# Will this change to a Trainium2 kernel pass its check?

The kernel runs 3 model parts in a row (gptneo, difft, gpt2xl) on the 8 cores of one Trainium2 chip. It is written with Tile and Bass and kept as a source tree under src/, which a build step joins into one file. The check builds it, runs it in the instruction-level simulator with the race detector on, and compares the outputs with a reference. The source before the change passes.

## The change

~~~diff
--- a/src/gptneo/ffn.py
+++ b/src/gptneo/ffn.py
@@ -8,25 +8,30 @@
 UP = M // 2
 def hidden(k, g):
     return (k.m.hid0, k.m.hid1, k.m.hid2)[g]
-def up(k, at, n, g, j):
-    m, s, pe, act = k.m, k.s, k.pe, k.act
+def up(k, at, n, g, j, i):
+    if i == 0:
+        at["up", g] = n
+        n += 1
+    m, s, pe, act, slot = k.m, k.s, k.pe, k.act, at["up", g]
     h = hT(k, g)
     nt = len(GROUPS[g])
     w = nt * 128
-    b = n % G
-    if j == 0:
+    b = slot % G
+    if i == 0 and j == 0:
         pe.wait_ge(getattr(s, f"ag_h{g}"), 16)
-    if g == 0 and j == 0:
-        landed(pe, k, J["up0"])
-        landed(pe, k, J["up1"])
-    pe.wait_ge(s.gfree[b], n // G)
-    for i in range(2):
-        col = (2 * j + i) * 128
-        out = k.bank[b][:, i * w : i * w + w].rearrange("p (r t) -> p r t", r=8)
-        for c in range(C):
-            last = pe.matmul(out, m.up[:, c, col : col + 128], h[:, :, c, :], start=c == 0, stop=c == C - 1)
+        if g == 0:
+            landed(pe, k, J["up0"])
+            landed(pe, k, J["up1"])
+    if i == 0:
+        pe.wait_ge(s.gfree[b], slot // G)
+    col = (2 * j + i) * 128
+    out = k.bank[b][:, i * w : i * w + w].rearrange("p (r t) -> p r t", r=8)
+    for c in range(C):
+        last = pe.matmul(out, m.up[:, c, col : col + 128], h[:, :, c, :], start=c == 0, stop=c == C - 1)
+    if i == 0:
+        return n
     last.then_inc(s.gfull[b], 1)
-    act.wait_ge(s.gfull[b], n // G + 1)
+    act.wait_ge(s.gfull[b], slot // G + 1)
     for i in range(2):
         c = 2 * j + i
         last = act.activation(
@@ -35,8 +40,7 @@
             func=ACT.Gelu_apprx_tanh, bias=m.vc1[:, B_UP + c : B_UP + c + 1],
         )
     last.then_inc(s.gfree[b], 1)
-    at["up", g] = n
-    return n + 1
+    return n
 def down(k, at, n, x, u):
     m, s, pe = k.m, k.s, k.pe
     i, cb = u // 4, u % 4
--- a/src/schedule.py
+++ b/src/schedule.py
@@ -69,12 +69,13 @@
         n = go(k, at, n, *steps)
     return n
 def feed(k, at, n):
-    up, down = (lambda g, j: (ffn.up, g, j)), (lambda g, u: (ffn.down, g, u))
+    half, down = (lambda g, j, i: (ffn.up, g, j, i)), (lambda g, u: (ffn.down, g, u))
+    up = lambda g, *js: [half(g, j, i) for j in js for i in range(2)]
     n = go(
-        k, at, n, (attn.scores, 4), up(0, 0), (attn.weights, 4), (exchange.attn_fold, 1), (attn.mix, 4), (exchange.attn_centre, 1), (oproj.tile, 4),
-        (load, lambda k, end: dplan.attention_loads(k, end) + xplan.query_loads(k, end), ("o", 4)), (exchange.attn_norm, 1, True), up(0, 1), up(0, 2),
-        (exchange.attn_fold, 2), up(0, 3), (exchange.attn_centre, 2), up(1, 0), (exchange.attn_norm, 2, True),
-        *(up(1, j) for j in range(1, 4)), *(up(2, j) for j in range(4)),
+        k, at, n, (attn.scores, 4), *up(0, 0), (attn.weights, 4), (attn.mix, 4), half(0, 1, 0), (exchange.attn_fold, 1), (oproj.tile, 4),
+        (load, lambda k, end: dplan.attention_loads(k, end) + xplan.query_loads(k, end), ("o", 4)), (exchange.attn_centre, 1), half(0, 1, 1),
+        (exchange.attn_norm, 1, True), *up(0, 2), (exchange.attn_fold, 2), half(0, 3, 0), (exchange.attn_centre, 2), half(0, 3, 1),
+        (exchange.attn_norm, 2, True), *up(1, *range(4)), *up(2, *range(4)),
         (load, dplan.gate_loads, ("up", 2)),
     )
     q, kk = 0, 1
@@ -90,8 +91,8 @@
     up, down = (lambda g, c: (dffn.up, g, c)), (lambda g, u: (dffn.down, g, u))
     n = go(
         k, at, n, (dqkv.heads, 1, q), (dqkv.heads, 1, kk), (dqkv.turn, 1, q), (dqkv.values, 1), (neo_out.last,), (dex.attn_fold, 0), (dqkv.turn, 1, kk),
-        (dqkv.heads, 2, q), (rows.prepare, 0, k.m.y0T[:], E["d3"]), (dattn.scores, 1), (dex.attn_norm, 0, False), (rows.publish, 0, k.m.y0T[:]),
-        (dattn.weights, 1), (dattn.turn, 1),
+        (dqkv.heads, 2, q), (rows.prepare, 0, k.m.y0T[:], E["d3"]), (dattn.scores, 1), (dattn.weights, 1), (dattn.turn, 1),
+        (dex.attn_norm, 0, False), (rows.publish, 0, k.m.y0T[:]),
         (dqkv.heads, 2, kk), (dattn.scores, 2), (dattn.mix, 1), (dqkv.turn, 2, q), (dqkv.values, 2), (load, xplan.first_keys, ("dv", 2)),
         (dattn.weights, 2), (dattn.out, 1), (doproj.tile, 1), (dattn.turn, 2), (dqkv.turn, 2, kk), (dattn.mix, 2), up(0, 0), (dattn.out, 2),
         (doproj.tile, 2), up(0, 1), (own.fetch,), (dattn.scores, 3), up(0, 2), up(0, 3), (dattn.weights, 3), (dattn.turn, 3), down(0, 0),
@@ -104,12 +105,11 @@
         (load, xplan.up_load), up(1, 2), up(1, 3), (xattn.mix,), (load, xplan.down_loads), down(1, 0), down(1, 1), down(1, 2),
         (xblocks.oproj,), *(down(1, u) for u in range(3, 6)), (xex.attn_out,), up(2, 0), (rows.arrived, 0), (dex.fold_out, 1), up(2, 1), up(2, 2),
         (rows.prepare, 1, k.m.y1T[:, :, :48], E["e1"]), (rows.publish, 1, k.m.y1T[:, :, :48]), up(2, 3), (xblocks.up,), *(down(2, u) for u in range(3)),
-        (rows.arrived, 1),
     )
 def gpt2xl(k, at, n):
     last, y2 = k.m.y1T[:, :, 48:], k.m.y2T[:]
     go(
-        k, at, n, (xblocks.down,), (dex.fold_out, 2), (rows.prepare, 2, last, E["e2"]), (rows.publish, 2, last), (xex.fold_out,),
+        k, at, n, (xblocks.down,), (rows.arrived, 1), (dex.fold_out, 2), (rows.prepare, 2, last, E["e2"]), (rows.publish, 2, last), (xex.fold_out,),
         (rows.prepare, 3, y2, E["x1"]), (rows.publish, 3, y2), (rows.arrived, 2), (rows.arrived, 3),
     )
 
~~~

## Review

The diff splits the ffn.up step into two halves and reorders feed, the dex.attn_norm and rows.arrived steps in src/schedule.py. How do go, load and the slot number n pass from step to step?

~~~text
$ cat -n src/schedule.py | sed -n '1,80p'
1	from src import layout, sections
2	from src.common import consts, own, rows, stream
3	from src.common.ctx import G
4	from src.difft import attn as dattn
5	from src.difft import exchange as dex
6	from src.difft import ffn as dffn
7	from src.difft import oproj as doproj
8	from src.difft import plan as dplan
9	from src.difft import prep as dprep
10	from src.difft import qkv as dqkv
11	from src.gpt2xl import attn as xattn
12	from src.gpt2xl import blocks as xblocks
13	from src.gpt2xl import enter as xenter
14	from src.gpt2xl import exchange as xex
15	from src.gpt2xl import keys as xkeys
16	from src.gpt2xl import plan as xplan
17	from src.gpt2xl import qkv as xqkv
18	from src.gptneo import attn, exchange, ffn, norm_in, oproj, own_in, plan, qkv
19	from src.gptneo import config as neo
20	from src.gptneo import out as neo_out
21	from src.loads import J
22	from src.order import E
23	def run(k):
24	    layout.take(k)
25	    with sections.section(k):
26	        at = {}
27	        n = front(k, at)
28	        n = feed(k, at, n)
29	        n = difft(k, at, n)
30	        gpt2xl(k, at, n)
31	        sections.finish(k)
32	    sections.store(k)
33	def go(k, at, n, *steps):
34	    for step, *args in steps:
35	        after = step(k, at, n, *args)
36	        n = n if after is None else after
37	    return n
38	def load(k, at, n, make, *slots):
39	    stream.issue(k, J, make(k, *([(k.s.gfull[at[j] % G], at[j] // G + 1)] for j in slots)))
40	def front(k, at):
41	    first, rest = plan.loads(k, consts.loads(k))
42	    stream.issue(k, J, first)
43	    k.pid = k.sp.partition_id()
44	    stream.issue(k, J, rest(dplan.small(k) + xplan.small(k)))
45	    k.act.preload_act_table_set(own.TABLE)
46	    consts.fill(k)
47	    n = go(k, at, 0, (norm_in.stats, 0))
48	    consts.build(k)
49	    n = go(k, at, n, (norm_in.scale, 0), (norm_in.turn, 0, 0), (norm_in.turn, 0, 1))
50	    for t in range(neo.T):
51	        steps = [
52	            (norm_in.stats, t + 1), (qkv.queries, t), (attn.scores, t - 1), (norm_in.scale, t + 1), (qkv.keys, t), (norm_in.turn, t + 1, 0),
53	            (attn.weights, t - 1), (qkv.values, t), (attn.mix, t - 1), (norm_in.turn, t + 1, 1), (oproj.tile, t - 1),
54	        ]
55	        steps = [s for s in steps if 0 <= s[1] < neo.T]
56	        if t == 2:
57	            steps += [(consts.vectors, i) for i in range(5)]
58	        if t == 3:
59	            steps.insert(2, (consts.settle,))
60	            steps.insert(4, (own_in.load, 0))
61	            steps.insert(8, (own_in.load, 1))
62	            steps.insert(11, (exchange.attn_fold, 0))
63	            steps.append((exchange.attn_centre, 0))
64	        if t == 4:
65	            steps = [
66	                (qkv.queries, 4), (exchange.attn_norm, 0, False), (qkv.keys, 4), (attn.scores, 3), (qkv.values, 4), (attn.weights, 3), (attn.mix, 3),
67	                (oproj.tile, 3),
68	            ]
69	        n = go(k, at, n, *steps)
70	    return n
71	def feed(k, at, n):
72	    up, down = (lambda g, j: (ffn.up, g, j)), (lambda g, u: (ffn.down, g, u))
73	    n = go(
74	        k, at, n, (attn.scores, 4), up(0, 0), (attn.weights, 4), (exchange.attn_fold, 1), (attn.mix, 4), (exchange.attn_centre, 1), (oproj.tile, 4),
75	        (load, lambda k, end: dplan.attention_loads(k, end) + xplan.query_loads(k, end), ("o", 4)), (exchange.attn_norm, 1, True), up(0, 1), up(0, 2),
76	        (exchange.attn_fold, 2), up(0, 3), (exchange.attn_centre, 2), up(1, 0), (exchange.attn_norm, 2, True),
77	        *(up(1, j) for j in range(1, 4)), *(up(2, j) for j in range(4)),
78	        (load, dplan.gate_loads, ("up", 2)),
79	    )
80	    q, kk = 0, 1
~~~

The schedule showed n threaded through go, load waiting on gfull at a recorded slot, and attn_fold, oproj.tile and attn_centre now falling between half(0, 1, 0) and half(0, 1, 1). G is imported from common.ctx there. How many banks does G count?

~~~text
$ cat -n src/common/ctx.py | sed -n '1,60p'
1	import types
2	from concourse import mybir
3	BF16, F32 = mybir.dt.bfloat16, mybir.dt.float32
4	ACT = mybir.ActivationFunctionType
5	ALU = mybir.AluOpType
6	AX = mybir.AxisListType
7	ALL = ("core_a", "core_b", "hbm")
8	CORES = 8
9	G = 4
10	EPS = 1e-05
11	class Ctx:
12	    def __init__(self, tc, ins, outs):
13	        self.tc, self.nc, self.ins, self.outs = tc, tc.nc, ins, outs
14	        self.pe, self.act, self.dve = self.nc.tensor, self.nc.scalar, self.nc.vector
15	        self.pool, self.sp = self.nc.gpsimd, self.nc.sync
16	        self.m, self.s = types.SimpleNamespace(), types.SimpleNamespace()
17	        self.bank, self.placed = [], []
~~~

The changed order places oproj.tile for tile 4 between the two halves of the up step. How many slots of the bank ring does oproj.tile take, which banks does it wait on, and what does it signal?

~~~text
$ cat -n src/gptneo/oproj.py | sed -n '1,60p'
1	from src.common import exchange, rows
2	from src.common.ctx import G
3	from src.common.stream import landed
4	from src.gptneo.config import GROUP_OF, GROUPS, H
5	from src.gptneo.exchange import send
6	from src.loads import J
7	from src.order import E
8	def tile(k, at, n, t):
9	    m, s, pe = k.m, k.s, k.pe
10	    g, nmix = GROUP_OF[t], at["mix", t]
11	    part = exchange.buffer(k, E[f"o{g}"])[0][:, t - GROUPS[g][0], :]
12	    after = exchange.free(k, E[f"o{g}"])
13	    mix = (m.mix0, m.mix1)[t % 2]
14	    pe.wait_ge(s.gfree[nmix % G], nmix // G + 1)
15	    if t == 0:
16	        landed(pe, k, J["wo"])
17	    for cb in range(4):
18	        b = (n + cb) % G
19	        pe.wait_ge(s.gfree[b], (n + cb) // G)
20	        for hh in range(H):
21	            last = pe.matmul(k.bank[b][:], mix[:, hh, :], m.wo[:, hh, cb * 512 : cb * 512 + 512], start=hh == 0, stop=hh == H - 1)
22	        last.then_inc(s.gfull[b], 1)
23	        rows.evacuate(k, n + cb, part[:, cb * 512 : cb * 512 + 512], 512, after)
24	    at["o", t] = n + 3
25	    if t == GROUPS[g][-1]:
26	        send(k, GROUPS[g], E[f"o{g}"], n + 3, getattr(s, f"a2a_o{g}"))
27	    return n + 4
~~~

G is 4 at ctx.py line 9, and oproj.py lines 17 to 27 take four consecutive slots n to n+3, each with a PE wait on gfree at line 19. The hazard list: H1, oproj's last slot reaches the bank of the open half half(0, 1, 0); H2, the same for attn_fold, attn_centre and half(0, 3, 0); H3, accumulate state of a half-filled bank; H4, the moved attn_norm and rows.arrived. How does rows.evacuate free a slot, and what does rows.arrived touch?

~~~text
$ cat -n src/common/rows.py | sed -n '1,70p'
1	from src.common import exchange
2	from src.common.chunks import columns
3	from src.common.ctx import ACT, BF16, G
4	def evacuate(k, n, out, width, after=()):
5	    b = n % G
6	    eng = k.dve if n % 2 else k.act
7	    for sem, value in after:
8	        eng.wait_ge(sem, value)
9	    eng.wait_ge(k.s.gfull[b], n // G + 1)
10	    src = k.bank[b][: out.shape[0], :width]
11	    if n % 2:
12	        ins = eng.tensor_copy(out=out, in_=src)
13	    else:
14	        ins = eng.activation(out=out, in_=src, func=ACT.Copy)
15	    ins.then_inc(k.s.gfree[b], 1)
16	def complete(eng, k, n):
17	    for j in (n - 1, n):
18	        eng.wait_ge(k.s.gfree[j % G], j // G + 1)
19	def turn(k, n, yT, ready, out, after=()):
20	    pe, s = k.pe, k.s
21	    p, chunks, tok = yT.shape
22	    pe.wait_ge(*ready)
23	    for c0 in range(0, chunks, 8):
24	        b = n % G
25	        pe.wait_ge(s.gfree[b], n // G)
26	        bank = k.bank[b][:].bitcast(BF16)
27	        here = min(8, chunks - c0)
28	        for j in range(here):
29	            last = pe.transpose(bank[:tok, j * p : j * p + p], yT[:, c0 + j, :], k.m.identb[:p, :p])
30	        last.then_inc(s.gfull[b], 1)
31	        eng = k.dve if n % 2 else k.act
32	        for pair in after:
33	            eng.wait_ge(*pair)
34	        eng.wait_ge(s.gfull[b], n // G + 1)
35	        copy = eng.tensor_copy if n % 2 else eng.copy
36	        src = bank[:tok, : here * p].rearrange("t (c p) -> t p c", p=p)
37	        for lo, hi, dst in columns(out[:tok, :], chunks * p, range(c0, c0 + here)):
38	            last = copy(out=dst.rearrange("t c p -> t p c"), in_=src[:, :, lo - c0 : hi - c0])
39	        last.then_inc(s.gfree[b], 1)
40	        n += 1
41	    return n
42	def prepare(k, at, n, j, yT, e):
43	    n = turn(k, n, yT, (k.s.ex_v, 10 * (e + 1)), k.m.yrow[:], [(k.s.txy, exchange.READ * j)] if j else [])
44	    at["y", j] = n - 1
45	    return n
46	def publish(k, at, n, j, yT):
47	    p, chunks, tok = yT.shape
48	    complete(k.pool, k, at["y", j])
49	    exchange.gather_rows(k, k.m.yrow[:tok, : chunks * p], k.rows[j][:, :, :], getattr(k.s, f"rx_y{j}"), k.s.txy)
50	def arrived(k, at, n, j):
51	    k.pool.wait_ge(getattr(k.s, f"rx_y{j}"), exchange.SENDERS)
52	    k.pool.nop().then_inc(getattr(k.s, f"y{j}"), 1)
~~~

rows.py lines 4 to 15 show one increment of gfree per slot, after a wait on gfull, and lines 50 to 52 show rows.arrived as a Pool wait and nop. For H1 the count that oproj's fourth slot waits on matters. Which lines of src/ set up, increment or clear gfree?

~~~text
$ grep -rnE gfree src
src/gptneo/norm_in.py:35:        pe.wait_ge(s.gfree[b], n // G)
src/gptneo/norm_in.py:53:    last.then_inc(s.gfree[b], 1)
src/gptneo/attn.py:12:    pe.wait_ge(s.gfree[nq % G], nq // G + 1)
src/gptneo/attn.py:62:    pe.wait_ge(s.gfree[nv % G], nv // G + 1)
src/gptneo/attn.py:63:    pe.wait_ge(s.gfree[b], n // G)
src/gptneo/attn.py:74:    act.activation(out=out[:].rearrange("p h e -> p (h e)"), in_=k.bank[b][:, : H * 128], func=ACT.Copy).then_inc(s.gfree[b], 1)
src/gptneo/ffn.py:22:    pe.wait_ge(s.gfree[b], n // G)
src/gptneo/ffn.py:37:    last.then_inc(s.gfree[b], 1)
src/gptneo/ffn.py:48:        pe.wait_ge(s.gfree[at["up", g] % G], at["up", g] // G + 1)
src/gptneo/ffn.py:52:    pe.wait_ge(s.gfree[b], n // G)
src/gptneo/qkv.py:19:        pe.wait_ge(s.gfree[j % G], j // G + 1)
src/gptneo/qkv.py:21:        pe.wait_ge(s.gfree[n % G], n // G)
src/gptneo/qkv.py:36:    ).then_inc(s.gfree[n % G], 1)
src/gptneo/qkv.py:45:        pe.wait_ge(s.gfree[b], n // G)
src/gptneo/qkv.py:50:    dve.tensor_copy(out=m.v[:, t, :], in_=k.bank[b][:, : H * E]).then_inc(s.gfree[b], 1)
src/gptneo/oproj.py:14:    pe.wait_ge(s.gfree[nmix % G], nmix // G + 1)
src/gptneo/oproj.py:19:        pe.wait_ge(s.gfree[b], (n + cb) // G)
src/common/rows.py:15:    ins.then_inc(k.s.gfree[b], 1)
src/common/rows.py:18:        eng.wait_ge(k.s.gfree[j % G], j // G + 1)
src/common/rows.py:25:        pe.wait_ge(s.gfree[b], n // G)
src/common/rows.py:39:        last.then_inc(s.gfree[b], 1)
src/common/sems.py:27:    k.s.gfree = [k.tc.alloc_semaphore(f"gfree{b}") for b in range(G)]
src/difft/attn.py:63:    pe.wait_ge(s.gfree[nv % G], nv // G + 1)
src/difft/attn.py:64:    pe.wait_ge(s.gfree[b], n // G)
src/difft/attn.py:77:        act.wait_ge(s.gfree[mix_1 % G], mix_1 // G + 1)
src/difft/attn.py:82:    ).then_inc(s.gfree[b], 1)
src/difft/attn.py:90:    pe.wait_ge(s.gfree[nmix % G], nmix // G + 1)
src/difft/attn.py:91:    pe.wait_ge(s.gfree[b], n // G)
src/difft/attn.py:100:    dve.tensor_copy(out=mixT[:].rearrange("p h q -> p (h q)"), in_=bank[:E, : H * 128]).then_inc(s.gfree[b], 1)
src/difft/ffn.py:20:    pe.wait_ge(s.gfree[b], n // G)
src/difft/ffn.py:29:        act.wait_ge(s.gfree[sg_2 % G], sg_2 // G + 1)
src/difft/ffn.py:38:    ).then_inc(s.gfree[b], 1)
src/difft/ffn.py:47:        pe.wait_ge(s.gfree[nup % G], nup // G + 1)
src/difft/ffn.py:50:    pe.wait_ge(s.gfree[b], n // G)
src/difft/qkv.py:18:    pe.wait_ge(s.gfree[b], n // G)
src/difft/qkv.py:31:    last.then_inc(s.gfree[b], 1)
src/difft/qkv.py:49:    pe.wait_ge(s.gfree[b], n // G)
src/difft/qkv.py:56:    dve.tensor_copy(out=m.d_v[:, t0 : t0 + nt, :].rearrange("p t e -> p (t e)"), in_=k.bank[b][:, : nt * V]).then_inc(s.gfree[b], 1)
src/difft/qkv.py:67:    pe.wait_ge(s.gfree[b], nh // G + 1)
src/difft/qkv.py:68:    pe.wait_ge(s.gfree[r], n // G)
(63 lines in all)
~~~

The grep printed 40 of 63 gfree lines, enough for gptneo and common: sems.py line 27 allocates one semaphore per ring bank and the increments listed there sit at evacuations, but the rest, in the later sections, was not printed. The changed order puts exchange.attn_fold(1) and attn_centre(1) around oproj.tile. Do they take slots of the ring, wait on PE, or release a bank?

~~~text
$ cat -n src/gptneo/exchange.py | sed -n '1,70p'
1	from src.common import exchange, own, rows
2	from src.common.ctx import ALU
3	from src.gptneo.config import A, B_DOWN, B_M, C, D, G_M, GROUPS
4	from src.order import E, Q
5	def tokens(tiles):
6	    return slice(tiles[0] * A, (tiles[-1] + 1) * A)
7	def send(k, tiles, x, n, rx):
8	    rows.complete(k.pool, k, n)
9	    src, read = exchange.buffer(k, x)
10	    t0, nt = tiles[0], len(tiles)
11	    exchange.scatter_rows(k, src[:, :nt, :], k.m.recv[:, t0 : t0 + nt, :], rx, read, A)
12	def attn_fold(k, at, n, g):
13	    m, s = k.m, k.s
14	    e, q = E[f"o{g}"], Q[f"o{g}"]
15	    x = m.res[:, :, tokens(GROUPS[g])]
16	    if e == 0:
17	        k.pe.wait_ge(s.res, 2)
18	        k.dve.wait_ge(s.res, 2)
19	    ps = own.fold(k, e, (getattr(s, f"a2a_o{g}"), exchange.SENDERS), [m.recv[:, t, :] for t in GROUPS[g]], m.sel16, D, C, A)
20	    own.add(k, e, x, ps, x)
21	    own.sums(k, e, q, x, 128, C, mean=True)
22	def attn_centre(k, at, n, g):
23	    own.centred(k, E[f"o{g}"], Q[f"o{g}"], k.m.res[:, :, tokens(GROUPS[g])], 128, C, D)
24	def attn_norm(k, at, n, g, load):
25	    m, s = k.m, k.s
26	    e, q = E[f"o{g}"], Q[f"o{g}"]
27	    x = m.res[:, :, tokens(GROUPS[g])]
28	    w = x.shape[2]
29	    own.rstd(k, e, q, w, 128, D, True, load)
30	    h, sent = own.buffer(k, q)
31	    own.apply(k, e, q, h[:, : C * w].rearrange("p (c t) -> p c t", c=C), 128, C, m.vc1[:, G_M : G_M + C], m.vc1[:, B_M : B_M + C])
32	    bias = m.vc1[:, B_DOWN : B_DOWN + C].unsqueeze(2).to_broadcast([128, C, w])
33	    k.dve.tensor_tensor(out=x, in0=x, in1=bias, op=ALU.add).then_inc(s.res, 1)
34	    k.pool.wait_ge(s.ex_v, own.DVE * (e + 1))
35	    exchange.gather(k, h[:, : C * w], hT(k, g).rearrange("p r c t -> p r (c t)"), getattr(s, f"ag_h{g}"), sent)
36	def hT(k, g):
37	    return (k.m.hT0, k.m.hT1, k.m.hT2)[g][:]
~~~

The gptneo exchange.py functions, lines 12 to 35, return nothing, so go leaves n unchanged across attn_fold and attn_centre; much of the work lies in own, but lines 17 to 18 hold waits on PE and DVE, and lines 33 to 35 hold attn_norm's DVE add, Pool wait and gather. For H1 the order of PE instructions decides. What kind of section does schedule.py line 25 take from sections?

~~~text
$ cat -n src/sections.py | sed -n '1,60p'
1	from concourse import mybir
2	from src.common import arena
3	from src.common.ctx import BF16
4	PARTS = ((0, 0, 5, 2048), (1, 0, 3, 1536), (1, 3, 4, 1536))
5	def section(k):
6	    s = k.s
7	    k.rows = [k.nc.dram_tensor(f"rows{j}", [8, 16 * (hi - lo), w], BF16) for j, (_, lo, hi, w) in enumerate(PARTS)]
8	    k.rows.append(k.nc.dram_tensor("rows3", [8, 6, 1600], BF16))
9	    done = {(getattr(s, f"y{j}"), 1): [t[:, :, :]] for j, t in enumerate(k.rows)}
10	    done[s.fin, 4] = arena.everything(k)
11	    return k.tc.tile_critical(name="layers", done=done)
12	def finish(k):
13	    s = k.s
14	    for sem, uses in ((s.tx0, 8), (s.tx1, 7), (s.txh0, 5), (s.txh1, 5), (s.txy, 4), (s.txx, 1)):
15	        k.pool.wait_ge(sem, 16 * uses)
16	    for eng in (k.pe, k.act, k.dve, k.pool):
17	        eng.nop().then_inc(s.fin, 1)
18	def store(k):
19	    with k.tc.manual_schedule(engines={mybir.EngineType.SP}):
20	        for (o, lo, hi, _), src in zip(PARTS, k.rows):
21	            for t in range(lo, hi):
22	                rows = k.outs[o][t * 128 : t * 128 + 128, :].rearrange("(s a) d -> s a d", s=8)
23	                k.sp.dma_start(out=rows, in_=src[:, (t - lo) * 16 : (t - lo) * 16 + 16, :], max_dma_last_dim=2048)
24	        k.sp.dma_start(out=k.outs[2].rearrange("(s a) d -> s a d", s=8), in_=k.rows[3][:, :, :])
~~~

sections.py line 11 wraps all of front, feed, difft and gpt2xl in one tile_critical region named layers, but those lines do not show whether each engine keeps its order inside. What do the docs say about tile_critical and the order of its instructions?

~~~text
$ grep -rnE tile_critical docs
(library or docs, not printed)
~~~

The grep pointed to docs/trainium-docs/programming-models/02-tile.md, where line 118 says that the body of such a section is raw Bass and that Tile puts no waits from one of its instructions to another. Whether instructions keep their order per engine was not yet shown. What do the lines from 116 on say about program order and about checks on waits that cannot be met?

~~~text
$ cat -n docs/trainium-docs/programming-models/02-tile.md | sed -n '114,172p'
(library or docs, not printed)
~~~

Lines 118 and 166 to 169 of 02-tile.md showed that the body is raw code, that Tile does not order its instructions against each other by waits, and that with done= a mistake in it may go uncaught and hang. For H2 and H3, own.fold, own.centred and own.rstd, called in exchange.py lines 19 to 29, could use banks of the ring. Where does src/ place and index the banks?

~~~text
$ grep -rnE 'bank\b.*(append|alloc|=)|psum|PSUM|placed\.append|k\.bank\[[^b]' src
src/gptneo/own_in.py:13:    ps = k.bank[7][:].bitcast(BF16)[:, : 8 * T * A].rearrange("p (c t) -> p c t", c=8)
src/gptneo/norm_in.py:36:    bank = k.bank[b][:].bitcast(BF16)
src/gptneo/norm_in.py:39:        last = pe.transpose(bank[:, j * 128 : j * 128 + 128], m.xn[:].rearrange("t (p c) -> t c p", c=C)[:, c, :], m.identb[:])
src/gptneo/attn.py:15:        out = k.bank[4 + hh]
src/gptneo/attn.py:22:        dve.reduce_max(out=m.mx[:, hh : hh + 1], in_=k.bank[4 + hh][:, :w], axis=AX.X).then_inc(s.at_v, 1)
src/gptneo/attn.py:29:            out=m.p[:, hh, :w], in_=k.bank[4 + hh][:, :w], func=ACT.Exp, scale=SCALE, bias=m.nm[:, hh : hh + 1], accum_out=m.rs[:, hh : hh + 1]
src/gptneo/attn.py:41:    pT = k.bank[6][:].bitcast(BF16)
src/gptneo/attn.py:67:                k.bank[b][:, hh * 128 : hh * 128 + 128], m.v[:, first + j, hh * E : hh * E + E], m.pT[:, hh, j, :], start=j == 0, stop=j == nk - 1
src/gptneo/attn.py:74:    act.activation(out=out[:].rearrange("p h e -> p (h e)"), in_=k.bank[b][:, : H * 128], func=ACT.Copy).then_inc(s.gfree[b], 1)
src/gptneo/ffn.py:25:        out = k.bank[b][:, i * w : i * w + w].rearrange("p (r t) -> p r t", r=8)
src/gptneo/ffn.py:34:            in_=k.bank[b][:, i * w : i * w + w].rearrange("p (r t a) -> p r t a", r=8, t=nt),
src/gptneo/ffn.py:54:        last = pe.matmul(k.bank[b][:], hid[:, c, :], m.dn[:, c, cb * 512 : cb * 512 + 512], start=c == 0, stop=c == M - 1)
src/gptneo/qkv.py:11:        out = k.bank[n % G][:, (part * H + hh) * 128 : (part * H + hh + 1) * 128]
src/gptneo/qkv.py:29:    bank = k.bank[n % G]
src/gptneo/qkv.py:33:    act.activation(out=q[:].rearrange("p h e -> p (h e)"), in_=bank[:, : H * 128], func=ACT.Copy)
src/gptneo/qkv.py:35:        out=m.kT[:, :, t * 128 : t * 128 + 128], in_=bank[:, H * 128 :].rearrange("p (h e) -> p h e", h=H), func=ACT.Copy
src/gptneo/qkv.py:47:        last = pe.matmul(k.bank[b][:, : H * E], h[:, c, :], m.wv[:, c, :], start=c == 0, stop=c == C - 1)
src/gptneo/oproj.py:21:            last = pe.matmul(k.bank[b][:], mix[:, hh, :], m.wo[:, hh, cb * 512 : cb * 512 + 512], start=hh == 0, stop=hh == H - 1)
src/common/ctx.py:17:        self.bank, self.placed = [], []
src/common/arena.py:8:    k.placed.append(t)
src/common/arena.py:15:    k.psum = k.nc.alloc_psum_tensor("psum", [128, 8 * 512], F32)
src/common/arena.py:16:    k.bank = [k.psum[:, b * 512 : b * 512 + 512] for b in range(8)]
src/common/arena.py:18:    return [t[:] for t in (*k.placed, k.psum)]
src/common/rows.py:26:        bank = k.bank[b][:].bitcast(BF16)
src/common/rows.py:36:        src = bank[:tok, : here * p].rearrange("t (c p) -> t p c", p=p)
src/common/consts.py:77:    ps = k.bank[7][:].bitcast(BF16)[:width, :n]
src/common/own.py:19:    out = k.bank[7][:p, : chunks * n * a].rearrange("p (c t) -> p c t", c=chunks)
src/common/own.py:25:def add(k, e, out, psum, res, alone=False):
src/common/own.py:27:    k.dve.tensor_tensor(out=out, in0=res, in1=psum, op=ALU.add).then_inc(k.s.ex_v, DVE if alone else 1)
src/common/own.py:32:    k.pe.matmul(k.bank[7][:p, lo:hi], k.m.ones[:p, :p], k.m.ex_st[:p, lo:hi], start=True, stop=True).then_inc(k.s.ex_pe, count[0])
src/common/own.py:50:    dve.tensor_scalar(out=m.ex_mm[:p, :n], in0=k.bank[7][:p, :n], scalar1=1.0 / width, scalar2=None, op0=ALU.mult).then_inc(s.ex_v, 1)
src/common/own.py:63:    act.activation(out=m.ex_ln[:p, :n], in_=k.bank[7][:p, :n], func=ACT.Ln, scale=1.0 / width, bias=m.eps[:p, 0:1]).then_inc(s.ex_a, 1)
src/difft/attn.py:15:        out = k.bank[4 + hh]
src/difft/attn.py:20:        dve.reduce_max(out=st("mx")[:, hh : hh + 1], in_=k.bank[4 + hh][:, :w], axis=AX.X).then_inc(s.ds_v, 1)
src/difft/attn.py:28:            out=p[:, hh, :w], in_=k.bank[4 + hh][:, :w], func=ACT.Exp, scale=SCALE, bias=st("nm")[:, hh : hh + 1], accum_out=st("rs")[:, hh : hh + 1]
src/difft/attn.py:45:    pT = k.bank[6][:].bitcast(BF16)
src/difft/attn.py:92:    bank = k.bank[b][:].bitcast(BF16)
src/difft/ffn.py:22:        out = k.bank[b][:, i * w : i * w + w].rearrange("p (r t) -> p r t", r=8)
src/difft/ffn.py:30:    act.activation(out=sg[:, :w], in_=k.bank[b][:, :w], func=ACT.Silu).then_inc(s.sg_a, 1)
src/difft/ffn.py:37:        in1=k.bank[b][:, w : 2 * w].rearrange("p (r t a) -> p r t a", r=8, a=A), op=ALU.mult,
(71 lines in all)
~~~

arena.py line 16 makes eight banks; ring slots index bank n % G, while own.py lines 19, 32, 50 and 63 use bank 7, so H2 and H3 share no ring bank with own. Which PE or ACT waits does own.py hold?

~~~text
$ cat -n src/common/own.py | sed -n '1,80p'
1	from src.common.chunks import chunk
2	from src.common.ctx import ACT, ALU, AX
3	PE, DVE, NORM = 3, 10, 3
4	TABLE = "natural_log_exp_and_others"
5	def fetch(k, at, n):
6	    k.act.preload_act_table_set(TABLE)
7	def buffer(k, q):
8	    h, sent = ((k.m.hown0, k.s.txh0), (k.m.hown1, k.s.txh1))[q % 2]
9	    if q >= 2:
10	        k.dve.wait_ge(sent, 16 * (q // 2))
11	    return h, sent
12	def fold(k, e, rx, parts, sel, width, chunks, a, alone=False):
13	    p = width // chunks
14	    pe, s = k.pe, k.s
15	    pe.wait_ge(*rx)
16	    if e:
17	        pe.wait_ge(s.ex_v, DVE * e - 3)
18	    n = len(parts)
19	    out = k.bank[7][:p, : chunks * n * a].rearrange("p (c t) -> p c t", c=chunks)
20	    for t, rows in enumerate(parts):
21	        for c in range(chunks):
22	            last = pe.matmul(out[:, c, t * a : t * a + a], chunk(rows, width, c), sel, start=True, stop=True)
23	    last.then_inc(s.ex_pe, PE if alone else 1)
24	    return out
25	def add(k, e, out, psum, res, alone=False):
26	    k.dve.wait_ge(k.s.ex_pe, PE * e + 1)
27	    k.dve.tensor_tensor(out=out, in0=res, in1=psum, op=ALU.add).then_inc(k.s.ex_v, DVE if alone else 1)
28	def shaped(t, p, chunks, n):
29	    return t[:p, : chunks * n].rearrange("p (c t) -> p c t", c=chunks)
30	def totals(k, count, p, lo, hi):
31	    k.pe.wait_ge(k.s.ex_v, count[1])
32	    k.pe.matmul(k.bank[7][:p, lo:hi], k.m.ones[:p, :p], k.m.ex_st[:p, lo:hi], start=True, stop=True).then_inc(k.s.ex_pe, count[0])
33	def sums(k, e, q, x, p, chunks, mean):
34	    s, act, dve, m = k.s, k.act, k.dve, k.m
35	    n = x.shape[2]
36	    src = x
37	    if not mean:
38	        src = shaped(m.ex_sq, p, chunks, n)
39	        act.wait_ge(s.ex_v, DVE * e + 1)
40	        act.activation(out=src, in_=x, func=ACT.Square).then_inc(s.ex_a, 1)
41	        dve.wait_ge(s.ex_a, NORM * q + 1)
42	    dve.wait_ge(s.ex_v, DVE * e + 1)
43	    dve.tensor_reduce(out=m.ex_st[:p, :n], in_=src.rearrange("p c t -> p t c"), axis=AX.X, op=ALU.add).then_inc(s.ex_v, 1)
44	def centred(k, e, q, x, p, chunks, width):
45	    s, act, dve, m = k.s, k.act, k.dve, k.m
46	    n = x.shape[2]
47	    ta, sq = shaped(m.ex_ta, p, chunks, n), shaped(m.ex_sq, p, chunks, n)
48	    totals(k, (1, DVE * e + 2), p, 0, n)
49	    dve.wait_ge(s.ex_pe, PE * e + 2)
50	    dve.tensor_scalar(out=m.ex_mm[:p, :n], in0=k.bank[7][:p, :n], scalar1=1.0 / width, scalar2=None, op0=ALU.mult).then_inc(s.ex_v, 1)
51	    dve.wait_ge(s.ex_v, DVE * e + 3)
52	    dve.tensor_tensor(out=ta, in0=x, in1=m.ex_mm[:p, :n].unsqueeze(1).to_broadcast([p, chunks, n]), op=ALU.subtract).then_inc(s.ex_v, 1)
53	    act.wait_ge(s.ex_v, DVE * e + 4)
54	    act.activation(out=sq, in_=ta, func=ACT.Square).then_inc(s.ex_a, 1)
55	    dve.wait_ge(s.ex_a, NORM * q + 1)
56	    dve.tensor_reduce(out=m.ex_st[:p, :n], in_=sq.rearrange("p c t -> p t c"), axis=AX.X, op=ALU.add).then_inc(s.ex_v, 1)
57	def rstd(k, e, q, n, p, width, mean, load):
58	    s, act, m = k.s, k.act, k.m
59	    totals(k, (1, DVE * e + 5) if mean else (2, DVE * e + 2), p, 0, n)
60	    if load:
61	        fetch(k, None, None)
62	    act.wait_ge(s.ex_pe, PE * e + 3)
63	    act.activation(out=m.ex_ln[:p, :n], in_=k.bank[7][:p, :n], func=ACT.Ln, scale=1.0 / width, bias=m.eps[:p, 0:1]).then_inc(s.ex_a, 1)
64	    act.wait_ge(s.ex_a, NORM * q + 2)
65	    act.activation(out=m.ex_rs[:p, :n], in_=m.ex_ln[:p, :n], func=ACT.Exp, scale=-0.5).then_inc(s.ex_a, 1)
66	def gained(k, e, x, p, chunks, gain):
67	    n = x.shape[2]
68	    ta = shaped(k.m.ex_ta, p, chunks, n)
69	    k.pool.wait_ge(k.s.ex_v, DVE * e + 1)
70	    k.pool.tensor_tensor(out=ta, in0=x, in1=gain.unsqueeze(2).to_broadcast([p, chunks, n]), op=ALU.mult).then_inc(k.s.ex_g, 1)
71	def apply(k, e, q, h, p, chunks, gain, bias):
72	    s, dve, m = k.s, k.dve, k.m
73	    n = h.shape[2]
74	    over_t = lambda ap: ap.unsqueeze(2).to_broadcast([p, chunks, n])
75	    ta, tb = shaped(m.ex_ta, p, chunks, n), shaped(m.ex_sq, p, chunks, n)
76	    dve.wait_ge(s.ex_a, NORM * q + 3)
77	    dve.tensor_tensor(out=tb, in0=ta, in1=m.ex_rs[:p, :n].unsqueeze(1).to_broadcast([p, chunks, n]), op=ALU.mult).then_inc(s.ex_v, 2)
78	    dve.wait_ge(s.ex_v, DVE * e + 7)
79	    dve.tensor_tensor(out=ta, in0=tb, in1=over_t(gain), op=ALU.mult).then_inc(s.ex_v, 1)
80	    dve.wait_ge(s.ex_v, DVE * e + 8)
~~~

own.py lines 15 to 23 and 31 to 32 put PE waits and bank 7 matmuls in fold and totals, with no increment of gfree, so H1 gets no release from them, and H2's attn_centre(2) takes no slot. The diff moves dex.attn_norm behind dattn.weights and dattn.turn. Do these two functions touch bank 7 or the ex_ semaphores, and how do they wait?

~~~text
$ cat -n src/difft/attn.py | sed -n '1,60p'
1	from src.common.ctx import ACT, ALU, AX, BF16, G
2	from src.difft.config import E, GROUP_OF, H, SCALE, V
3	from src.difft.plan import double, single
4	SMALL = {"mx": (0, 2), "nm": (2, 4), "rs": (4, 6), "ri": (6, 8), "co": (8, 10), "ss": (10, 11), "ln": (11, 12), "rstd": (12, 13)}
5	def stats(k, i):
6	    t = double(k, "d_st", i)
7	    return lambda name: t[:, SMALL[name][0] : SMALL[name][1]]
8	def scores(k, at, n, i):
9	    m, s, pe, act, dve = k.m, k.s, k.pe, k.act, k.dve
10	    w = (i + 1) * 128
11	    p, st, q, q0 = double(k, "d_p", i), stats(k, i), single(k, "d_q", i), i * 128 if i else 0
12	    pe.wait_ge(s.rt_v, 4 * (GROUP_OF[i] + 1))
13	    pe.wait_ge(s.ds_x, 2 * i)
14	    for hh in range(H):
15	        out = k.bank[4 + hh]
16	        pe.matmul(out[:, :w], q[:, hh, q0 : q0 + 128], m.d_k[:, hh, :w], start=True, stop=False)
17	        pe.matmul(out[:, w - 128 : w], m.identb[:], m.maskd[:], start=False, stop=True).then_inc(s.ds_pe, 1)
18	    for hh in range(H):
19	        dve.wait_ge(s.ds_pe, 2 * i + 1 + hh)
20	        dve.reduce_max(out=st("mx")[:, hh : hh + 1], in_=k.bank[4 + hh][:, :w], axis=AX.X).then_inc(s.ds_v, 1)
21	    dve.wait_ge(s.ds_v, 3 * i + 2)
22	    dve.tensor_scalar(out=st("nm"), in0=st("mx"), scalar1=-SCALE, scalar2=None, op0=ALU.mult).then_inc(s.ds_v, 1)
23	    act.wait_ge(s.ds_v, 3 * i + 3)
24	    if i >= 2:
25	        act.wait_ge(s.dw_pe, i - 1)
26	    for hh in range(H):
27	        act.activation(
28	            out=p[:, hh, :w], in_=k.bank[4 + hh][:, :w], func=ACT.Exp, scale=SCALE, bias=st("nm")[:, hh : hh + 1], accum_out=st("rs")[:, hh : hh + 1]
29	        ).then_inc(s.ds_x, 1)
30	def weights(k, at, n, i):
31	    m, s, dve = k.m, k.s, k.dve
32	    w = (i + 1) * 128
33	    p, st = double(k, "d_p", i), stats(k, i)
34	    dve.wait_ge(s.ds_x, 2 * i + 2)
35	    dve.reciprocal(out=st("ri"), in_=st("rs")).then_inc(s.ds_w, 1)
36	    dve.wait_ge(s.ds_w, 4 * i + 1)
37	    dve.tensor_tensor(out=st("co"), in0=st("ri"), in1=m.cutv[:], op=ALU.mult).then_inc(s.ds_w, 1)
38	    dve.wait_ge(s.ds_w, 4 * i + 2)
39	    dve.tensor_scalar(out=p[:, 0, :w], in0=p[:, 0, :w], scalar1=st("co")[:, 0:1], scalar2=None, op0=ALU.mult).then_inc(s.ds_w, 1)
40	    dve.wait_ge(s.ds_w, 4 * i + 3)
41	    dve.scalar_tensor_tensor(out=p[:, 1, :w], in0=p[:, 1, :w], scalar=st("co")[:, 1:2], in1=p[:, 0, :w], op0=ALU.mult, op1=ALU.add).then_inc(s.ds_w, 1)
42	def turn(k, at, n, i):
43	    m, s, pe, dve = k.m, k.s, k.pe, k.dve
44	    p, dst = double(k, "d_p", i), single(k, "d_pT", i)
45	    pT = k.bank[6][:].bitcast(BF16)
46	    pe.wait_ge(s.ds_w, 4 * i + 4)
47	    pe.wait_ge(s.dw_v, i)
48	    for j in range(i + 1):
49	        last = pe.transpose(pT[:, j * 128 : j * 128 + 128], p[:, 1, j * 128 : j * 128 + 128], m.identb[:])
50	    last.then_inc(s.dw_pe, 1)
51	    dve.wait_ge(s.dw_pe, i + 1)
52	    if i:
53	        mix_1 = at["dm", i - 1]
54	        dve.wait_ge(s.gfull[mix_1 % G], mix_1 // G + 1)
55	    dve.tensor_copy(out=dst[:, : i + 1, :].rearrange("p j q -> p (j q)"), in_=pT[:, : (i + 1) * 128]).then_inc(s.dw_v, 1)
56	def mix(k, at, n, i):
57	    at["dm", i] = n
58	    nv = at["dv", GROUP_OF[i]]
59	    m, s, pe, act, dve = k.m, k.s, k.pe, k.act, k.dve
60	    b = n % G
~~~

difft/attn.py showed dattn.weights and dattn.turn on the ds_ and dw_ semaphores and bank 6, without bank 7 and without an ex_ wait. What remains open is the moved rows.arrived, with its y1 signal and its Pool surroundings. Does the run stop at H1, where PE waits for the bank of half(0, 1, 0)?

## Verdict

1. The change splits ffn.up. half(0, 1, 0) takes slot n on bank n % 4 and returns n + 1; gfull, and the ACT evacuation that increments gfree, come with half(0, 1, 1).
2. Before, both halves ran in one step, so an up slot was signalled before PE went on to the next step.
3. H1, decisive: attn_fold(1) and oproj.tile(4) now stand between the halves. attn_fold takes no slot (exchange.py 12 to 21). oproj.tile takes four slots, n + 1 to n + 4 (oproj.py 17 to 27). With G = 4 (ctx.py 9) the last lies on bank n % 4, and line 19 makes PE wait for gfree at (n + 4) // 4 = n // 4 + 1. That increment is slot n's own release, which needs the gfull of half(0, 1, 1), later on PE. gfree is counted once per slot (rows.py 15 and the diff). The section is raw code (sections.py 11, 02-tile.md 118); likely PE keeps the written order there, with the half behind the wait. PE waits for ever.
4. H2: attn_centre(2) takes no slot (exchange.py 22 to 23), so half(0, 3, 0) and half(0, 3, 1) are safe.
5. H3: own uses bank 7 (own.py 19, 32), outside the ring; closed.
6. H4: dattn.weights and dattn.turn use bank 6 and ds_ and dw_ semaphores (difft/attn.py 30 to 55), not bank 7; the moved rows.arrived stays open, but comes after the stall.

Forecast: deadlock.

## The check

~~~text
tile_stack_gptneo_difft_gpt2xl.py: 41 modules, 1818 lines
E   concourse.bass_interp.DeadlockException: Deadlock detected!
Core 1 deadlocked waiting for Sem179 (gfull2), sem=10 is_ge 12 in I-1644
Core 1 deadlocked waiting for Sem183 (gfree2), sem=10 is_ge 11 in I-1634
Core 1 deadlocked waiting for Sem179 (gfull2), sem=10 is_ge 12 in I-1638
Core 1 deadlocked waiting for Sem108 (ex_pe), sem=4 is_ge 5 in I-1687
Core 1 deadlocked waiting for Sem183 (gfree2), sem=10 is_ge 12 in I-1641
(cores stuck: [0, 1, 2, 3, 4, 5, 6, 7]; every core's waits and its program are in check.log)
1 failed
~~~

## Finding the cause

The run stopped in a deadlock on gfull2, gfree2 and ex_pe, as H1 describes for PE and bank 2. The message does not say which engines hold I-1634, I-1638, I-1641, I-1644 and I-1687. What does check.log name for each of these five waits?

~~~text
$ grep -rnE 'I-(1634|1638|1641|1644|1687)\b' check.log
18: Core 1 deadlocked waiting for Sem179 (gfull2), sem=10 is_ge 12 in instruction I-1644
19: Core 1 deadlocked waiting for Sem183 (gfree2), sem=10 is_ge 11 in instruction I-1634
20: Core 1 deadlocked waiting for Sem179 (gfull2), sem=10 is_ge 12 in instruction I-1638
21: Core 1 deadlocked waiting for Sem108 (ex_pe), sem=4 is_ge 5 in instruction I-1687
22: Core 1 deadlocked waiting for Sem183 (gfree2), sem=10 is_ge 12 in instruction I-1641
1221: Core 2 deadlocked waiting for Sem179 (gfull2), sem=10 is_ge 12 in instruction I-1644
1222: Core 2 deadlocked waiting for Sem183 (gfree2), sem=10 is_ge 11 in instruction I-1634
1223: Core 2 deadlocked waiting for Sem179 (gfull2), sem=10 is_ge 12 in instruction I-1638
1224: Core 2 deadlocked waiting for Sem108 (ex_pe), sem=4 is_ge 5 in instruction I-1687
1225: Core 2 deadlocked waiting for Sem183 (gfree2), sem=10 is_ge 12 in instruction I-1641
2019: Core 6 deadlocked waiting for Sem179 (gfull2), sem=10 is_ge 12 in instruction I-1644
2020: Core 6 deadlocked waiting for Sem183 (gfree2), sem=10 is_ge 11 in instruction I-1634
2021: Core 6 deadlocked waiting for Sem179 (gfull2), sem=10 is_ge 12 in instruction I-1638
2022: Core 6 deadlocked waiting for Sem108 (ex_pe), sem=4 is_ge 5 in instruction I-1687
2023: Core 6 deadlocked waiting for Sem183 (gfree2), sem=10 is_ge 12 in instruction I-1641
2063: Core 5 deadlocked waiting for Sem179 (gfull2), sem=10 is_ge 12 in instruction I-1644
2064: Core 5 deadlocked waiting for Sem183 (gfree2), sem=10 is_ge 11 in instruction I-1634
2065: Core 5 deadlocked waiting for Sem179 (gfull2), sem=10 is_ge 12 in instruction I-1638
2066: Core 5 deadlocked waiting for Sem108 (ex_pe), sem=4 is_ge 5 in instruction I-1687
2067: Core 5 deadlocked waiting for Sem183 (gfree2), sem=10 is_ge 12 in instruction I-1641
(80 lines in all)
~~~

check.log agrees with H1: I-1634 and I-1641 wait for gfree2, I-1638 and I-1644 for gfull2, and I-1687 for ex_pe; the printed lines name no engine. The diff also sets rows.arrived(1) behind xblocks.down. Do the lines of src/gpt2xl/blocks.py show Pool work in down that needs the y1 arrival before it?

~~~text
$ cat -n src/gpt2xl/blocks.py | sed -n '1,80p'
1	from src.common import exchange, rows
2	from src.common.ctx import ACT, ALU, G
3	from src.common.stream import landed
4	from src.gpt2xl.config import A, B, B_UP, BLOCK, C, D, HP, LAST, M
5	from src.loads import J
6	from src.order import E
7	def partial(k, n, lhs, weights, x, rx):
8	    s, pe = k.s, k.pe
9	    part, after = exchange.buffer(k, x)[0][:B, 0, :D], exchange.free(k, x)
10	    for cb in range(D // BLOCK):
11	        b = (n + cb) % G
12	        pe.wait_ge(s.gfree[b], (n + cb) // G)
13	        for c, (part_lhs, w) in enumerate(zip(lhs, weights)):
14	            last = pe.matmul(k.bank[b][:B, :BLOCK], part_lhs, w[:, cb * BLOCK : cb * BLOCK + BLOCK], start=c == 0, stop=c == len(lhs) - 1)
15	        last.then_inc(s.gfull[b], 1)
16	        rows.evacuate(k, n + cb, part[:, cb * BLOCK : cb * BLOCK + BLOCK], BLOCK, after)
17	    n += D // BLOCK
18	    rows.complete(k.pool, k, n - 1)
19	    exchange.scatter_rows(k, part, k.m.x_recv[:], rx, exchange.buffer(k, x)[1], A)
20	    return n
21	def oproj(k, at, n):
22	    k.pe.wait_ge(k.s.xa_v, 16)
23	    landed(k.pe, k, J["x_wo"])
24	    return partial(k, n, [k.m.x_mix[:, hp, :] for hp in range(HP)], [k.m.x_wo[:, hp, :] for hp in range(HP)], E["x0"], k.s.a2a_x0)
25	def up(k, at, n):
26	    m, s, pe, act, dve = k.m, k.s, k.pe, k.act, k.dve
27	    b = n % G
28	    act.preload_act_table_set("gelu_apprx_tanh_and_others")
29	    pe.wait_ge(s.ag_g, 16)
30	    landed(pe, k, J["x_up"])
31	    landed(pe, k, J["x_up_4"])
32	    pe.wait_ge(s.gfree[b], n // G)
33	    for c2 in range(M):
34	        w = 128 if c2 < M - 1 else LAST
35	        out = k.bank[b][:w, c2 * B : c2 * B + B].rearrange("p (r t) -> p r t", r=8)
36	        for c in range(C):
37	            last = pe.matmul(out, m.x_up[:, c, c2 * 128 : c2 * 128 + w], m.x_h2[:, :, c, :], start=c == 0, stop=c == C - 1)
38	    last.then_inc(s.gfull[b], 1)
39	    dve.wait_ge(s.gfull[b], n // G + 1)
40	    full = M - 1
41	    dve.tensor_tensor(
42	        out=m.x_pre[:, :full, :], in0=k.bank[b][:, : full * B].rearrange("p (m t) -> p m t", m=full),
43	        in1=m.vc4[:, B_UP : B_UP + full].unsqueeze(2).to_broadcast([128, full, B]), op=ALU.add,
44	    ).then_inc(s.f_v, 1)
45	    dve.tensor_scalar(
46	        out=m.x_pre[:LAST, full, :], in0=k.bank[b][:LAST, full * B : M * B], scalar1=m.vc5[:, 0:1], scalar2=None, op0=ALU.add
47	    ).then_inc(s.gfree[b], 1)
48	    act.wait_ge(s.f_v, 1)
49	    act.activation(out=m.x_hid[:, :full, :], in_=m.x_pre[:, :full, :], func=ACT.Gelu_apprx_tanh).then_inc(s.f_a, 1)
50	    act.wait_ge(s.gfree[b], n // G + 1)
51	    act.activation(out=m.x_hid[:LAST, full, :], in_=m.x_pre[:LAST, full, :], func=ACT.Gelu_apprx_tanh).then_inc(s.f_a, 1)
52	    return n + 1
53	def down(k, at, n):
54	    k.pe.wait_ge(k.s.f_a, 2)
55	    for name in ("x_dn", "x_dl"):
56	        landed(k.pe, k, J[name])
57	    m = k.m
58	    height = [128] * (M - 1) + [LAST]
59	    return partial(k, n, [m.x_hid[:h, c, :] for c, h in enumerate(height)], [m.x_dn[:h, c, :] for c, h in enumerate(height)], E["x1"], k.s.a2a_x1)
~~~

How do lines 71 to 82 of src/schedule.py now read, and where does half(0, 1, 0) stand against oproj.tile and the load?

~~~text
$ cat -n src/schedule.py | sed -n '71,116p'
71	def feed(k, at, n):
72	    half, down = (lambda g, j, i: (ffn.up, g, j, i)), (lambda g, u: (ffn.down, g, u))
73	    up = lambda g, *js: [half(g, j, i) for j in js for i in range(2)]
74	    n = go(
75	        k, at, n, (attn.scores, 4), *up(0, 0), (attn.weights, 4), (attn.mix, 4), half(0, 1, 0), (exchange.attn_fold, 1), (oproj.tile, 4),
76	        (load, lambda k, end: dplan.attention_loads(k, end) + xplan.query_loads(k, end), ("o", 4)), (exchange.attn_centre, 1), half(0, 1, 1),
77	        (exchange.attn_norm, 1, True), *up(0, 2), (exchange.attn_fold, 2), half(0, 3, 0), (exchange.attn_centre, 2), half(0, 3, 1),
78	        (exchange.attn_norm, 2, True), *up(1, *range(4)), *up(2, *range(4)),
79	        (load, dplan.gate_loads, ("up", 2)),
80	    )
81	    q, kk = 0, 1
82	    return go(
83	        k, at, n, (own.fetch,), (dprep.cut,), *(down(0, u) for u in range(4)), (dprep.tables,), *(down(1, u) for u in range(5)), (dex.enter_fold, 0), down(1, 5),
84	        (dex.enter_norm, 0, False), down(1, 6), down(1, 7), *(down(2, u) for u in range(4)), (dqkv.heads, 0, q), (dqkv.heads, 0, kk),
85	        (dqkv.turn, 0, q), (dqkv.values, 0), (dqkv.turn, 0, kk), (dex.enter_fold, 1), down(3, 0), (dattn.scores, 0), (dex.enter_norm, 1, False),
86	        down(3, 1), (dattn.weights, 0), (dattn.turn, 0), (dex.enter_fold, 2), down(3, 2), (dattn.mix, 0), (dex.enter_norm, 2, False), down(3, 3),
87	        (dattn.out, 0), (doproj.tile, 0), (load, dplan.down_load, ("dn", 3)), (load, xplan.out_load, ("do", 0)), (load, xplan.other_loads),
88	    )
89	def difft(k, at, n):
90	    q, kk = 0, 1
91	    up, down = (lambda g, c: (dffn.up, g, c)), (lambda g, u: (dffn.down, g, u))
92	    n = go(
93	        k, at, n, (dqkv.heads, 1, q), (dqkv.heads, 1, kk), (dqkv.turn, 1, q), (dqkv.values, 1), (neo_out.last,), (dex.attn_fold, 0), (dqkv.turn, 1, kk),
94	        (dqkv.heads, 2, q), (rows.prepare, 0, k.m.y0T[:], E["d3"]), (dattn.scores, 1), (dattn.weights, 1), (dattn.turn, 1),
95	        (dex.attn_norm, 0, False), (rows.publish, 0, k.m.y0T[:]),
96	        (dqkv.heads, 2, kk), (dattn.scores, 2), (dattn.mix, 1), (dqkv.turn, 2, q), (dqkv.values, 2), (load, xplan.first_keys, ("dv", 2)),
97	        (dattn.weights, 2), (dattn.out, 1), (doproj.tile, 1), (dattn.turn, 2), (dqkv.turn, 2, kk), (dattn.mix, 2), up(0, 0), (dattn.out, 2),
98	        (doproj.tile, 2), up(0, 1), (own.fetch,), (dattn.scores, 3), up(0, 2), up(0, 3), (dattn.weights, 3), (dattn.turn, 3), down(0, 0),
99	        (dex.attn_fold, 1), (own.fetch,), (dattn.mix, 3), down(0, 1), down(0, 2), (dex.attn_norm, 1, False), (xkeys.turn, 0), (dattn.out, 3),
100	        (doproj.tile, 3), *((xkeys.turn, u) for u in range(1, 6)), (dex.fold_out, 0), (xenter.send,), (load, xplan.other_keys, ("do", 3)),
101	    )
102	    return go(
103	        k, at, n, up(1, 0), (dex.attn_fold, 2), (xenter.norm, True), up(1, 1), (dex.attn_norm, 2, False), (xenter.pick,), (xqkv.project,),
104	        (load, xplan.value_load, ("xq",)), *((xkeys.turn, u) for u in range(6, 12)), (own.fetch,), (xattn.scores,), (xattn.softmax,),
105	        (load, xplan.up_load), up(1, 2), up(1, 3), (xattn.mix,), (load, xplan.down_loads), down(1, 0), down(1, 1), down(1, 2),
106	        (xblocks.oproj,), *(down(1, u) for u in range(3, 6)), (xex.attn_out,), up(2, 0), (rows.arrived, 0), (dex.fold_out, 1), up(2, 1), up(2, 2),
107	        (rows.prepare, 1, k.m.y1T[:, :, :48], E["e1"]), (rows.publish, 1, k.m.y1T[:, :, :48]), up(2, 3), (xblocks.up,), *(down(2, u) for u in range(3)),
108	    )
109	def gpt2xl(k, at, n):
110	    last, y2 = k.m.y1T[:, :, 48:], k.m.y2T[:]
111	    go(
112	        k, at, n, (xblocks.down,), (rows.arrived, 1), (dex.fold_out, 2), (rows.prepare, 2, last, E["e2"]), (rows.publish, 2, last), (xex.fold_out,),
113	        (rows.prepare, 3, y2, E["x1"]), (rows.publish, 3, y2), (rows.arrived, 2), (rows.arrived, 3),
114	    )
~~~

xblocks.partial, blocks.py 7 to 20, has Pool wait on its own slots and send, with no y1 wait, so those lines show no need for rows.arrived(1) ahead of down. schedule.py line 75 shows half(0, 1, 0) ahead of oproj.tile and line 76 the load, then attn_centre(1) and half(0, 1, 1). Does the check pass once the half stands behind the load, with attn_centre(1) still between the halves?

Every core stops with PE's I-1634, oproj.tile's fourth block (weights at wo +1536, PSUM +1024), waiting for gfree2 >= 11 at 10. Line 75 of src/schedule.py puts half(0, 1, 0) before (oproj.tile, 4). That half takes slot n on bank 2 and signals nothing; its gfull2 comes from half(0, 1, 1), on line 76. oproj.tile takes slots n + 1 to n + 4, and with G = 4 the last one is again on bank 2, where oproj.py line 19 asks for the release of slot n. That release is ACT's after the second half, which stands behind I-1634 on PE. ACT's I-1638 and SP's I-1644 wait for gfull2 >= 12, Pool's I-1641 for gfree2 >= 12, and DVE's I-1687 for ex_pe >= 5 from attn_centre(1), also behind PE.

~~~diff
--- a/src/schedule.py
+++ b/src/schedule.py
@@ -72,8 +72,8 @@
     half, down = (lambda g, j, i: (ffn.up, g, j, i)), (lambda g, u: (ffn.down, g, u))
     up = lambda g, *js: [half(g, j, i) for j in js for i in range(2)]
     n = go(
-        k, at, n, (attn.scores, 4), *up(0, 0), (attn.weights, 4), (attn.mix, 4), half(0, 1, 0), (exchange.attn_fold, 1), (oproj.tile, 4),
-        (load, lambda k, end: dplan.attention_loads(k, end) + xplan.query_loads(k, end), ("o", 4)), (exchange.attn_centre, 1), half(0, 1, 1),
+        k, at, n, (attn.scores, 4), *up(0, 0), (attn.weights, 4), (attn.mix, 4), (exchange.attn_fold, 1), (oproj.tile, 4),
+        (load, lambda k, end: dplan.attention_loads(k, end) + xplan.query_loads(k, end), ("o", 4)), half(0, 1, 0), (exchange.attn_centre, 1), half(0, 1, 1),
         (exchange.attn_norm, 1, True), *up(0, 2), (exchange.attn_fold, 2), half(0, 3, 0), (exchange.attn_centre, 2), half(0, 3, 1),
         (exchange.attn_norm, 2, True), *up(1, *range(4)), *up(2, *range(4)),
         (load, dplan.gate_loads, ("up", 2)),
~~~

The check likely passes: between half(0, 1, 0) and half(0, 1, 1) only attn_centre(1) remains, which takes no slot of the ring, so oproj.tile no longer waits for a bank that is held open. The later reorderings in difft and gpt2xl have not run yet and are the remaining risk.

~~~text
tile_stack_gptneo_difft_gpt2xl.py: 41 modules, 1818 lines
Relative error of output 0 in the simulator: 4.185e-03
Relative error of output 1 in the simulator: 6.020e-03
Relative error of output 2 in the simulator: 7.295e-03
1 passed
~~~

## Why

In src/schedule.py the change put half(0, 1, 0) before (oproj.tile, 4) and half(0, 1, 1) after it. The first half takes a slot but signals no gfull. oproj.tile takes the next four slots, and G is 4, so its last block falls on the same bank. There PE's I-1634 waited for gfree2 >= 11 at 10: the missing increment is ACT's after the second half, which stood behind that wait on PE. The changed kernel deadlocked with all eight cores stuck. Moving only half(0, 1, 0), to behind attn_fold(1), oproj.tile and the load, made the check pass, with the other reorderings kept.

In these runs, four slots taken between an up slot's two halves deadlocked, whereas up slots with none taken between their halves passed, as in the source before the change.

Read before the verdict: src/schedule.py:1-80, src/common/ctx.py:1-60, src/gptneo/oproj.py:1-60, src/common/rows.py:1-70, src/gptneo/exchange.py:1-70, src/sections.py:1-60, docs/trainium-docs/programming-models/02-tile.md:114-172, src/common/own.py:1-80, src/difft/attn.py:1-60.
